# Will this change to a Trainium2 kernel pass its check?

The kernel runs 3 model parts in a row (pythia1b, helium, granmoe) on the 8 cores of one Trainium2 chip. It is written with Tile and Bass and kept as a source tree under src/, which a build step joins into one file. The check builds it, runs it in the instruction-level simulator with the race detector on, and compares the outputs with a reference. The source before the change passes.

## The change

~~~diff
--- a/src/granmoe/body.py
+++ b/src/granmoe/body.py
@@ -32,6 +32,6 @@
     finish.residual(k, 6)
 def late_rows(k):
     p_finish.open_late(k, (5, 0))
-    warm_wide(k, 6, 7, k.a["w_down"][:, 0, :512])
+    warm_wide(k, 6, 3, k.a["w_down"][:, 0, :512])
     k.pieces_late = p_finish.rows_late(k, (5, 0))
 
--- a/src/schedule.py
+++ b/src/schedule.py
@@ -63,6 +63,9 @@
     section.finish("rows_2", k.small["biases"].now())
     section.finish_loads("g_wo")
     section.finish("send_h", k.now("act"))
+    named = set(section.finished)
+    print("UNLISTED", sorted(n for n in k.a.touched if n not in named and not n.startswith("bank")))
+    print("BANKS", {b.number: [(m.sem.name if hasattr(m.sem,'name') else str(m.sem), m.value) for m in b.free] for b in k.banks})
 def forget_first(k):
     k.hid_ready, k.joined = {key: None for key in k.hid_ready}, [None] * 7
     k.mixed = k.folded_early = k.keys_repeated = k.cleared = k.kept = None
~~~

## Review

Nothing has been printed yet beyond the change, which alters the third argument of warm_wide in late_rows from 7 to 3 and adds two print lines in schedule.py. Where is warm_wide defined, and where else in src/ is it called?

~~~text
$ grep -rnE 'warm_wide|late_rows|open_late|rows_late' src
src/schedule.py:33:        section.finish("rows_late", *k.pieces_late)
src/schedule.py:37:    stored(k, "rows_late", store.prompt_late)
src/schedule.py:123:    g_body.late_rows(k)
src/schedule.py:126:    exchange.to_root(k, [*rows, z, from_first_columns(k, "rows_late", *k.pieces_late)])
src/common/warm.py:6:def warm_wide(k, count, bank, moving):
src/common/store.py:15:    _rows(k, k.outs[0][EARLY:HALF, :], k.a["rows_late"])
src/pythia1b/plan.py:42:    ("rows_late", "w1", 32768, (LATE, 2048), BF16, "hdown", "final"),
src/pythia1b/finish.py:36:def open_late(k, banks):
src/pythia1b/finish.py:42:def rows_late(k, banks):
src/pythia1b/finish.py:51:        lane = k.a["rows_late"][:, :OWN].rearrange("p (q j) -> p j q", j=2)[:, j, :]
src/granmoe/body.py:4:from src.common.warm import warm_wide
src/granmoe/body.py:33:def late_rows(k):
src/granmoe/body.py:34:    p_finish.open_late(k, (5, 0))
src/granmoe/body.py:35:    warm_wide(k, 6, 7, k.a["w_down"][:, 0, :512])
src/granmoe/body.py:36:    k.pieces_late = p_finish.rows_late(k, (5, 0))
~~~

The grep showed warm_wide defined at src/common/warm.py line 6 and its one call at src/granmoe/body.py line 35, with open_late and rows_late in src/pythia1b/finish.py. How does warm_wide write its bank, and does it acquire or release a tile?

~~~text
$ cat -n src/common/warm.py | sed -n '1,40p'
1	from src.common.shapes import P
2	def warm(k, count, bank=0):
3	    k.bank(bank)
4	    for _ in range(count):
5	        k.pe.matmul(k.a.f32(bank, P, P), k.a["ident"], k.a["ones"], start=True, stop=True)
6	def warm_wide(k, count, bank, moving):
7	    k.bank(bank)
8	    for _ in range(count):
9	        k.pe.matmul(k.a.f32(bank, P, 512), k.a["ident"], moving, start=True, stop=True)
~~~

The grep placed open_late at line 36 and rows_late at line 42 of src/pythia1b/finish.py. Which banks do these two functions use, and which waits stand on the tensor engine before and after the warm matmuls?

~~~text
$ cat -n src/pythia1b/finish.py | sed -n '1,70p'
1	from src.common.exchange import arrival
2	from src.common.fold import sum_parts
3	from src.common.kit import ALU, take
4	from src.common.shapes import CORES, EARLY, HALF, LATE, OWN, P
5	from src.pythia1b.plan import B_OUT
6	ROWS_OF = {
7	    "b": ((1, slice(64, 128), 0), (2, slice(0, 128), 64)),
8	    "early": ((0, slice(0, 128), 0),),
9	}
10	WIDTH = {"b": HALF, "early": EARLY}
11	def residual(k, part, bank):
12	    k.bank(bank)
13	    k.hold(k.pe, k.small["rest"].now())
14	    out, steps = k.a.f32(bank, P, 2, WIDTH[part]), [(j, *row) for j in range(2) for row in ROWS_OF[part]]
15	    for step in steps:
16	        j, n, rows, at = step
17	        x = k.a["x_own"][rows, n, :].rearrange("p (q j) -> p j q", j=2)[:, j, :]
18	        tokens, last = out[:, j, at : at + rows.stop - rows.start], step == steps[-1]
19	        inst = k.pe.matmul(tokens, x, k.a["ident"][rows, rows], start=step == steps[0], stop=last, skip_group_check=True)
20	    return k.done("pe", inst)
21	def _add(k, part, lane, bank, parts, opened):
22	    bias, own = k.a["bias"][:, B_OUT + lane : B_OUT + lane + 1], k.a["own_" + part][:, lane, :]
23	    k.hold(k.dve, opened)
24	    mark = k.done("dve", k.dve.scalar_tensor_tensor(own, k.a.f32(bank, P, 2, WIDTH[part])[:, lane, :], bias, parts, ALU.add, ALU.add))
25	    if lane == 1:
26	        k.release(bank, mark)
27	    return mark
28	def fold_b(k, lane, bank, opened):
29	    k.hold(k.dve, arrival(k, f"part_b{lane}"))
30	    take(sum_parts(k, k.a[f"recv_b{lane}"]))
31	    return _add(k, "b", lane, bank, k.a["fold_tmp"][:, 0, :HALF], opened)
32	def fold_early(k, bank, opened):
33	    k.hold(k.dve, arrival(k, "part_early"))
34	    take(sum_parts(k, k.a["recv_early"]))
35	    return [_add(k, "early", j, bank, k.a["fold_tmp"][:, 0, j * EARLY : (j + 1) * EARLY], opened) for j in range(2)][-1]
36	def open_late(k, banks):
37	    for j, bank in enumerate(banks):
38	        k.bank(bank)
39	        out, lane = k.a.f32(bank, LATE, P), lambda rows: rows.rearrange("p (q j) -> p j q", j=2)[:, j, :]
40	        k.pe.matmul(out, k.a["ident"][:LATE, :LATE], lane(k.a["x_own"][:LATE, 1, :]), start=True, stop=False, skip_group_check=True)
41	        k.pe.matmul(out, k.a["pick_biases"][:, :LATE], lane(k.a["rows_2"][:3]), start=False, stop=False, skip_group_check=True)
42	def rows_late(k, banks):
43	    k.hold(k.pe, arrival(k, "part_late"))
44	    marks = []
45	    for j, (bank, engine) in enumerate(zip(banks, ("act", "dve"))):
46	        for r in range(CORES):
47	            parts = k.a["recv_late"][:, r, j * LATE : (j + 1) * LATE]
48	            last = k.pe.matmul(k.a.f32(bank, LATE, P), parts, k.a["ident"], start=False, stop=r == CORES - 1, skip_group_check=True)
49	        on, copy = (k.dve, k.dve.tensor_copy) if engine == "dve" else (k.act, k.act.copy)
50	        k.hold(on, k.done("pe", last))
51	        lane = k.a["rows_late"][:, :OWN].rearrange("p (q j) -> p j q", j=2)[:, j, :]
52	        marks.append(k.done(engine, copy(lane, k.a.f32(bank, LATE, P))))
53	        k.release(bank, marks[-1])
54	    return marks
~~~

The change adds three lines to src/schedule.py near line 63, which between them read k.a.touched, section.finished, b.free and m.sem. In what order does schedule.py call the sections around late_rows, and what surrounds the added prints?

~~~text
$ cat -n src/schedule.py | sed -n '1,80p'
1	from src.common import consts, exchange, store, vectors
2	from src.common.exchange import arrival, row_transfer, sent
3	from src.common.kit import take
4	from src.common.shapes import OWN
5	from src.granmoe import body as g_body
6	from src.granmoe import finish as g_finish
7	from src.granmoe import load as g_load
8	from src.granmoe import prepare
9	from src.granmoe import project
10	from src.helium import body as h_body
11	from src.helium import load as h_load
12	from src.pythia1b import load, norm, prompt, second
13	def run(k):
14	    with k.open("constants", ends=("pool",)):
15	        consts.emit(k)
16	        norm.constants(k)
17	        prepare.constants(k)
18	    with k.open("first") as section:
19	        layer_one(k)
20	        layer_two(k)
21	        finish_first(k, section)
22	        store.rows_landed(k, section, "rows_b")
23	    store.prompt_b(k)
24	    with k.open("second") as section:
25	        forget_first(k)
26	        end_of_layer_two(k)
27	        layer_three(k)
28	        store.rows_landed(k, section, "rows_early")
29	        section.finish("rows_h0", k.pieces_h[0])
30	        section.finish("rows_h1", k.pieces_h[1])
31	        section.finish("g_part recv_z", k.part_z)
32	        section.finish("g_rows", k.residual_kept)
33	        section.finish("rows_late", *k.pieces_late)
34	    store.prompt_early(k)
35	    stored(k, "rows_h0", store.helium_0)
36	    stored(k, "rows_h1", store.helium_1)
37	    stored(k, "rows_late", store.prompt_late)
38	    with k.open("final"):
39	        g_finish.fold(k, 1)
40	        exchange.all_sent(k)
41	    store.decoded(k)
42	def finish_first(k, section):
43	    section.finish("hid_b", k.keys_read)
44	    section.finish("h_hid h_root", k.joined[6])
45	    section.finish("w_o w_down recv_x", k.now("pe"))
46	    section.finish("h_down", k.now("pe"), *k.stream.marks("h_down"))
47	    for bank in k.banks[:4]:
48	        section.finish(f"bank{bank.number}", *bank.free)
49	    section.finish("x w_v w_q w_k h_a h_m w_up", k.up_done)
50	    section.finish("w_gate h_up_lo h_up_hi h_in0 h_in1 recv_b0 recv_b1", k.gate_up_done)
51	    section.finish("k_past", k.keys_read)
52	    section.finish("hid_a", k.hid_ready[0, 7])
53	    section.finish("mix_t", k.mixed)
54	    section.finish("own_b", k.folded_b)
55	    section.finish("f_q f_k f_v", k.weights_folded)
56	    section.finish("keys_t", k.keys_repeated)
57	    section.finish("recv_y0 recv_y1", k.h_in_ready[1, 7])
58	    section.finish("y_last", k.kept)
59	    section.finish("v_past v_stage0 v_stage1 v_stage2 v_stage3", k.values_made)
60	    section.finish("recv_z", k.parts_cleared)
61	    section.finish("g_x g_mix", k.cleared)
62	    section.finish("x_own", k.small["rest"].now())
63	    section.finish("rows_2", k.small["biases"].now())
64	    section.finish_loads("g_wo")
65	    section.finish("send_h", k.now("act"))
66	def forget_first(k):
67	    k.hid_ready, k.joined = {key: None for key in k.hid_ready}, [None] * 7
68	    k.mixed = k.folded_early = k.keys_repeated = k.cleared = k.kept = None
69	def stored(k, rows, out):
70	    with k.open(rows) as section:
71	        store.rows_landed(k, section, rows)
72	    out(k)
73	def layer_one(k):
74	    for sp_half, act_half in zip(load.prompt(k, 0), load.prompt(k, 1)):
75	        k.stream.load(k.sp, *sp_half)
76	        k.stream.load(k.act, *act_half)
77	    vectors.load_gains(k)
78	    vectors.load_small(k)
79	    k.stream.feed(load.projections(k) + load.up(k) + load.out(k))
80	    vectors.load_own(k)
~~~

warm_wide calls k.bank, then writes the bank on the tensor engine and releases nothing; open_late opens banks 5 and 0, rows_late accumulates into them. The second half of schedule.py was not shown. What precedes and follows late_rows in layer three?

~~~text
$ cat -n src/schedule.py | sed -n '80,150p'
80	    vectors.load_own(k)
81	    k.stream.feed(g_load.projections(k) + g_load.keys(k))
82	    prompt.projections(k, prompt.front(k))
83	    k.stream.feed(h_load.gate(k) + h_load.up_low(k), k.k_filled)
84	    prompt.attention_and_up(k)
85	    k.hold(k.pool, k.softmax_done)
86	    project.clear(k)
87	    second.up_first_half(k)
88	    k.stream.feed(h_load.up_high(k), k.up_done)
89	    second.down_second_half(k)
90	    second.turn_keys(k)
91	    k.folded_b = [second.gather_half_b(k, lane) for lane in range(2)][-1]
92	    prepare.repeat_keys(k)
93	    second.down_early(k, range(0, 16, 2))
94	    second.send_early(k)
95	    second.turn_half_b(k, second.RESIDUAL_BANK)
96	    halves = [row_transfer(k.a["piece_b"][:, n, :], k.a["rows_b"][:, n]) for n in range(2)]
97	    exchange.to_root(k, [exchange.Job("rows_b", halves, (*k.pieces_b, arrival(k, "y1")))])
98	    k.stream.feed(h_load.down(k) + g_load.output(k), arrival(k, "y1"), sent(k, "y1"), sent(k, "part_early"))
99	    project.keep_residual(k)
100	    prepare.load_library(k)
101	    h_body.squares(k, 0)
102	    h_body.squares(k, 1)
103	def layer_two(k):
104	    h_body.inputs(k)
105	    exchange.signal(k, "read", k.kept, *k.squared, k.h_in_ready[1, 7])
106	    h_body.gate_and_up(k)
107	    k.stream.feed(g_load.values(k), k.folded_early, k.h_in_ready[1, 7], *k.squared, k.kept, k.keys_read, sent(k, "rows_b"))
108	    prepare.sort_values(k)
109	    exchange.signal(k, "gated", k.gate_up_done)
110	    prepare.clear_parts(k)
111	    h_body.down_first(k)
112	    exchange.gather(k, "x", k.a["send_x"], k.a["recv_x"], k.shared, arrival(k, "read"))
113	    early = exchange.Job("rows_early", [row_transfer(k.a["piece_early"], k.a["rows_early"])], (k.piece_early, arrival(k, "gated")))
114	    exchange.to_root(k, [early])
115	def end_of_layer_two(k):
116	    take(h_body.down_lane(k, 0))
117	    h_body.send_lane(k, 0)
118	def layer_three(k):
119	    lane_1 = h_body.down_lane(k, 1)
120	    take(lane_1, 2)
121	    g_body.decode(k, lane_1)
122	    second.send_late(k, k.late_parts, arrival(k, "gated"))
123	    g_body.late_rows(k)
124	    z = exchange.Job("z", [(lambda rank: k.a["recv_z"][:, rank, :], k.a["g_part"])], (k.part_z,), from_root=False)
125	    rows = [from_first_columns(k, f"rows_h{n}", k.pieces_h[n]) for n in range(2)]
126	    exchange.to_root(k, [*rows, z, from_first_columns(k, "rows_late", *k.pieces_late)])
127	def from_first_columns(k, rows, *ready):
128	    return exchange.Job(rows, [row_transfer(k.a[rows][:, :OWN], k.a[rows])], ready, from_root=False)
~~~

Around late_rows, only lines 32 to 36 of body.py have been printed. Which banks do the functions of src/granmoe/body.py use before late_rows, in particular bank 3, bank 6 and bank 7?

~~~text
$ cat -n src/granmoe/body.py | sed -n '1,60p'
1	from src.common.fold import to_rows
2	from src.common.kit import take
3	from src.common.shapes import OWN
4	from src.common.warm import warm_wide
5	from src.granmoe import attend, finish, project
6	from src.helium import body as h_body
7	from src.helium import finish as h_finish
8	from src.pythia1b import finish as p_finish
9	from src.pythia1b import second
10	FILL = 2
11	def decode(k, lane_1):
12	    k.act.preload_act_table_set("natural_log_exp_and_others")
13	    late, lane_0 = second.down_late(k, (0, 1, 2, 3)), h_finish.fold_on_dve(k, 0)
14	    squared = project.inputs(k, 6)
15	    take(lane_1)
16	    h_body.send_lane(k, 1)
17	    project.root(k, 4, squared)
18	    projected = project.products(k, 5)
19	    take(late, FILL)
20	    project.keep(k, 5, projected)
21	    scored = attend.scores(k, 4)
22	    powers = attend.powers(k, 4, attend.top(k, 4, scored))
23	    take(late)
24	    k.late_parts = k.now("act")
25	    take(lane_0)
26	    folded = h_finish.fold(k, 1, 0)
27	    attend.sums(k, (6, 5), powers)
28	    halves = [(slice(96 * n, 96 * n + 96), k.a[f"rows_h{n}"][:, :OWN]) for n in range(2)]
29	    k.pieces_h = to_rows(k, k.a["own_h"], halves, 2, ("act", "dve"), folded, k.folded_h)
30	    mixed = attend.mix(k, 1)
31	    k.part_z = attend.output(k, 4, mixed)
32	    finish.residual(k, 6)
33	def late_rows(k):
34	    p_finish.open_late(k, (5, 0))
35	    warm_wide(k, 6, 7, k.a["w_down"][:, 0, :512])
36	    k.pieces_late = p_finish.rows_late(k, (5, 0))
~~~

Hazards that the change could open are bank 3 still live or released without order, k.bank(3) waiting on a mark that comes later, and attributes missing for the prints. Where are bank, release, touched, finished and free defined and used in src/?

~~~text
$ grep -rnE 'def bank|def release|\.banks|\.free\b|touched|finished|\.sem\b|class ' src
src/schedule.py:47:    for bank in k.banks[:4]:
src/schedule.py:48:        section.finish(f"bank{bank.number}", *bank.free)
src/common/kit.py:7:class Kit:
src/common/kit.py:13:        self.banks = [Bank(b) for b in range(8)]
src/common/kit.py:32:    def bank(self, number):
src/common/kit.py:33:        self.hold(self.pe, *self.banks[number].free)
src/common/kit.py:34:        self.banks[number].free = ()
src/common/kit.py:35:    def release(self, number, *marks):
src/common/kit.py:36:        self.banks[number].free += marks
src/common/arena.py:10:class Buffer:
src/common/arena.py:20:class Arena:
src/common/arena.py:31:        self.tensors, self.touched = {}, set()
src/common/arena.py:33:        self.touched.add(name)
src/common/arena.py:43:        self.touched.add(f"bank{bank}")
src/common/arena.py:47:        self.touched.add(f"bank{bank}")
src/common/stream.py:3:class Stream:
src/common/order.py:3:class Mark(NamedTuple):
src/common/order.py:7:class Count:
src/common/order.py:9:        self.k, self.sem, self.step, self.value = k, k.tc.alloc_semaphore(name), step, 0
src/common/order.py:11:        inst.then_inc(self.sem, self.step)
src/common/order.py:15:        return Mark(self.sem, self.value, self.k.section.name)
src/common/order.py:16:class Bank:
src/common/order.py:18:        self.number, self.free = number, ()
src/common/order.py:19:class Past(dict):
src/common/order.py:22:class Section:
src/common/order.py:24:        self.k, self.name, self.ends, self.finished = k, name, ends, {}
src/common/order.py:27:            self.finished[name] = marks
src/common/order.py:30:            self.finished[name] = self.k.stream.marks(name)
src/common/order.py:37:        for bank in k.banks:
src/common/order.py:38:            bank.free = ()
src/common/order.py:39:        k.a.touched.clear()
src/common/order.py:58:        lists = {(m.sem, m.value): [] for marks in self.finished.values() for m in marks}
src/common/order.py:59:        free = {f"bank{b.number}": b.free for b in k.banks}
src/common/order.py:60:        for name in sorted(k.a.touched):
src/common/order.py:61:            marks = self.finished.get(name) or free.get(name) or ends
src/common/order.py:63:                assert mark.section == self.name, f"{name}: finished at a mark of section {mark.section}"
src/common/order.py:64:                lists.setdefault((mark.sem, mark.value), []).append(k.a.whole(name))
src/common/order.py:67:                lists.setdefault((c.sem, c.value), [])
src/common/order.py:74:        key = (id(engine), id(mark.sem))
src/common/order.py:76:            engine.wait_ge(mark.sem, mark.value)
(46 lines in all)
~~~

The grep answered that k.bank holds the tensor engine on Bank.free and empties it, release appends, and both touched and finished exist, so the prints find their names. How does Section open, close and choose the end mark of each bank in src/common/order.py?

~~~text
$ cat -n src/common/order.py | sed -n '1,80p'
1	from typing import NamedTuple
2	ENGINES = ("pe", "act", "dve", "pool", "sp")
3	class Mark(NamedTuple):
4	    sem: object
5	    value: int
6	    section: str | None
7	class Count:
8	    def __init__(self, k, name, step=1):
9	        self.k, self.sem, self.step, self.value = k, k.tc.alloc_semaphore(name), step, 0
10	    def mark(self, inst):
11	        inst.then_inc(self.sem, self.step)
12	        self.value += self.step
13	        return self.now()
14	    def now(self):
15	        return Mark(self.sem, self.value, self.k.section.name)
16	class Bank:
17	    def __init__(self, number):
18	        self.number, self.free = number, ()
19	class Past(dict):
20	    def __missing__(self, name):
21	        return None
22	class Section:
23	    def __init__(self, k, name, ends):
24	        self.k, self.name, self.ends, self.finished = k, name, ends, {}
25	    def finish(self, names, *marks):
26	        for name in names.split():
27	            self.finished[name] = marks
28	    def finish_loads(self, names):
29	        for name in names.split():
30	            self.finished[name] = self.k.stream.marks(name)
31	    def __enter__(self):
32	        k = self.k
33	        assert k.section is None
34	        k.section, k.seen = self, {}
35	        for count in k.all_counts():
36	            count.value = 0
37	        for bank in k.banks:
38	            bank.free = ()
39	        k.a.touched.clear()
40	        k.loaded = Past()
41	        self.done = {}
42	        k.tc.no_sync_barrier()
43	        self.critical = k.tc.tile_critical(name=self.name, done=self.done)
44	        self.critical.__enter__()
45	        return self
46	    def __exit__(self, kind, value, trace):
47	        k = self.k
48	        if kind is None:
49	            self.list_done()
50	        k.section = None
51	        stop = self.critical.__exit__(kind, value, trace)
52	        if kind is None:
53	            k.tc.no_sync_barrier()
54	        return stop
55	    def list_done(self):
56	        k = self.k
57	        ends = [k.counts[name].now() for name in self.ends if k.counts[name].value]
58	        lists = {(m.sem, m.value): [] for marks in self.finished.values() for m in marks}
59	        free = {f"bank{b.number}": b.free for b in k.banks}
60	        for name in sorted(k.a.touched):
61	            marks = self.finished.get(name) or free.get(name) or ends
62	            for mark in marks:
63	                assert mark.section == self.name, f"{name}: finished at a mark of section {mark.section}"
64	                lists.setdefault((mark.sem, mark.value), []).append(k.a.whole(name))
65	        for c in k.all_counts():
66	            if c.value:
67	                lists.setdefault((c.sem, c.value), [])
68	        self.done.update(lists)
69	def hold(k, engine, marks):
70	    for mark in marks:
71	        if mark is None:
72	            continue
73	        assert mark.section in (None, k.section.name), f"a mark of section {mark.section} is waited for in {k.section.name}"
74	        key = (id(engine), id(mark.sem))
75	        if k.seen.get(key, 0) < mark.value:
76	            engine.wait_ge(mark.sem, mark.value)
77	            k.seen[key] = mark.value
~~~

order.py showed that a touched bank without finish or free marks ends at the nonzero counts named in the section's ends. body.py passes banks 0 to 3 to second.down_late; bank 7 is named there only in warm_wide's call at line 35. In helium/body.py, which functions write and keep bank 3?

~~~text
$ cat -n src/helium/body.py | sed -n '1,60p'
1	from src.common import exchange
2	from src.common.exchange import arrival, sent
3	from src.common.fold import to_rows
4	from src.common.shapes import EARLY
5	from src.helium import down, gate_up, norm
6	from src.pythia1b import finish
7	DOWN_BANKS = (0, 1, 2, 3)
8	EARLY_BANK, ROOT_BANK = 1, 7
9	LAST_BANK = 7
10	def squares(k, lane):
11	    norm.squares(k, lane, sent(k, "part_b0"), sent(k, "part_b1"))
12	def inputs(k):
13	    k.h_in_ready = {}
14	    for lane in range(2):
15	        norm.scale_input(k, lane)
16	    norm.add_squares(k)
17	def gate_and_up(k):
18	    k.joined, k.gated = [None] * 7, [None] * 7
19	    k.act.preload_act_table_set("natural_log_exp_and_others")
20	    opened = finish.residual(k, "early", EARLY_BANK)
21	    filled = gate_up.together(k, (0, 1, 2))
22	    k.folded_early = finish.fold_early(k, EARLY_BANK, opened)
23	    norm.root(k, ROOT_BANK)
24	    k.act.preload_act_table_set("silu_and_others")
25	    gate_up.scale(k, 0, filled)
26	    gate_up.scale(k, 1, filled)
27	    for f in range(4):
28	        gate_up.join(k, f)
29	        gate_up.scale(k, f + 2, filled if f == 0 else gate_up.single(k, f + 2))
30	    early_rows(k)
31	    gate_up.join(k, 4)
32	    gate_up.join(k, 5)
33	    gate_up.scale(k, 6, gate_up.single(k, 6))
34	    gate_up.join(k, 6)
35	    k.gate_up_done = k.now("pe")
36	def early_rows(k):
37	    (k.piece_early,) = to_rows(k, k.a["own_early"], [(slice(0, EARLY), k.a["piece_early"])], EARLY_BANK, ("act",), k.folded_early)
38	def down_first(k):
39	    for d in range(3):
40	        down.product(k, d, DOWN_BANKS[d], range(6))
41	    for d in range(8):
42	        bank = LAST_BANK if d == 7 else DOWN_BANKS[d % 4]
43	        down.keep_part(k, d, bank, down.product(k, d, bank, range(6, 7) if d < 3 else range(7)), "act")
44	def down_lane(k, lane):
45	    for n, d in enumerate(range(8 + lane, 16, 2)):
46	        bank = DOWN_BANKS[n % 4]
47	        down.keep_part(k, d, bank, down.product(k, d, bank, range(7)), "dve" if n % 2 else "act")
48	        yield
49	def send_lane(k, lane):
50	    send = exchange.lane_of(k.a["send_h"], lane)
51	    exchange.scatter(k, f"part_h{lane}", send, k.a[f"recv_h{lane}"], k.now("act"), k.now("dve"), arrival(k, "gated"))
~~~

Bank 3 is a DOWN_BANK of helium and the fourth bank of down_late. attend.py takes bank numbers as arguments from body.py lines 21 to 31. Does any of its functions touch a bank beyond the number passed, such as bank plus a lane?

~~~text
$ cat -n src/granmoe/attend.py | sed -n '1,80p'
1	from concourse import bass_isa, mybir
2	from src.common.kit import ACT, ALU
3	from src.common.shapes import P
4	from src.granmoe.config import LANES, NEW, PADDED, PAIRS, ROWS, SCORE_SCALE, SEQS
5	def rows_of(lane):
6	    return ROWS if lane < LANES - 1 else NEW + 1
7	def scores(k, bank):
8	    k.bank(bank)
9	    k.hold(k.pe, k.q_ready)
10	    out = k.a.f32(bank, P, LANES, 48)
11	    for lane in range(LANES):
12	        if lane == LANES - 1:
13	            k.hold(k.pe, k.key_ready)
14	        for pair in range(PAIRS):
15	            q = k.a["g_q"][:, pair, :, :].rearrange("p a g -> p (a g)")
16	            keys = k.a["keys_t"][:, pair, ROWS * lane : ROWS * lane + P]
17	            last = k.pe.matmul(out[:, lane, 4 * pair : 4 * pair + 4], keys, q, start=True, stop=True)
18	    return k.done("pe", last)
19	def top(k, bank, scored):
20	    out, top = k.a.f32(bank, P, LANES, 48), k.a["g_top"]
21	    k.hold(k.dve, scored)
22	    over_lanes = k.dve.tensor_reduce(top[:, 0, :], out.rearrange("p l n -> p n l"), axis=mybir.AxisListType.X, op=ALU.max)
23	    k.hold(k.pool, k.done("dve", over_lanes))
24	    return k.done("pool", k.pool.partition_all_reduce(top[:, 1, :], top[:, 0, :], P, bass_isa.ReduceOp.max))
25	def powers(k, bank, found):
26	    out, diff = k.a.f32(bank, P, LANES, 48), k.a["g_diff"]
27	    k.hold(k.dve, found)
28	    every = k.a["g_top"][:, 1, :].unsqueeze(1).broadcast_to([P, LANES, 48])
29	    subtracted = k.done("dve", k.dve.tensor_tensor(diff, out, every, ALU.subtract))
30	    k.release(bank, subtracted)
31	    k.hold(k.act, subtracted)
32	    return k.done("act", k.act.activation(k.a["g_p"], diff, ACT.Exp, scale=SCORE_SCALE))
33	def sums(k, banks, powers):
34	    for bank in banks:
35	        k.bank(bank)
36	    k.hold(k.pe, powers)
37	    p, total, new = k.a["g_p"], k.a.f32(banks[0], P, 48), k.a.f32(banks[1], P, 48)
38	    for lane in range(LANES):
39	        rows = rows_of(lane)
40	        last = k.pe.matmul(total, k.a["ones"][:rows, :], p[:rows, lane, :], start=lane == 0, stop=lane == LANES - 1)
41	    summed = k.done("pe", last)
42	    weighed = k.done("pe", k.pe.matmul(new, k.a["pick_new"], p[: NEW + 1, LANES - 1, :], start=True, stop=True))
43	    tmp = k.a["g_tmp"]
44	    k.hold(k.dve, summed)
45	    k.settle("dve", k.dve.reciprocal(tmp[:, 0, :], total))
46	    k.dve.tensor_tensor(tmp[:, 0, :], tmp[:, 0, :], k.a["parity"].rearrange("p r a g -> p (r a g)"), ALU.mult)
47	    k.hold(k.dve, weighed)
48	    v = k.a["g_v"].unsqueeze(2).broadcast_to([P, SEQS, 2])
49	    both = k.dve.tensor_tensor(tmp[:, 1, :].rearrange("p (t g) -> p t g", g=2), new.rearrange("p (t g) -> p t g", g=2), v, ALU.mult)
50	    ready = k.done("dve", both)
51	    for bank in banks:
52	        k.release(bank, ready)
53	def mix(k, bank):
54	    k.bank(bank)
55	    out, p = k.a.f32(bank, P, 48), k.a["g_p"]
56	    for pair in range(PAIRS):
57	        for lane in range(LANES):
58	            v, weights = k.a["v_past"][:, lane, P * pair : P * (pair + 1)], p[:ROWS, lane, 4 * pair : 4 * pair + 4]
59	            last = k.pe.matmul(out[:, 4 * pair : 4 * pair + 4], v, weights, start=lane == 0, stop=lane == LANES - 1)
60	    tmp = k.a["g_tmp"]
61	    k.hold(k.dve, k.done("pe", last), k.now("dve"))
62	    added = k.settle("dve", k.dve.tensor_tensor(tmp[:, 2, :], tmp[:, 1, :], out, ALU.add))
63	    k.release(bank, added)
64	    mixed = k.a["g_mix"][:, :PAIRS].rearrange("p r a g -> p (r a g)")
65	    return k.done("dve", k.dve.tensor_tensor(mixed, tmp[:, 2, :], tmp[:, 0, :], ALU.mult))
66	def output(k, bank, mixed):
67	    k.bank(bank)
68	    k.hold(k.pe, mixed, *k.stream.marks("g_wo"))
69	    out = k.a.f32(bank, P, 256)
70	    for i in range(4):
71	        for g in range(2):
72	            weights = k.a["g_mix"][:, :, :, g].rearrange("p r a -> p (r a)")
73	            rows, w = out[PADDED * i : PADDED * (i + 1), :], k.a["g_wo"][:, g, 256 * i : 256 * i + 256]
74	            last = k.pe.matmul(rows, weights, w, start=g == 0, stop=g == 1)
75	    k.hold(k.act, k.done("pe", last))
76	    kept = k.done("act", k.act.copy(k.a["g_part"], out))
77	    k.release(bank, kept)
78	    return kept
~~~

body.py line 29 passes bank 2 with two halves to to_rows, whose code is in src/common/fold.py. Does to_rows use bank 2 alone, or also bank 3?

~~~text
$ cat -n src/common/fold.py | sed -n '1,50p'
1	from src.common.kit import ALU
2	from src.common.shapes import CORES, P
3	def add_parts(k, out, recv):
4	    for r in range(CORES):
5	        last = k.pe.matmul(out, k.a["ident"], recv[:, r, :], start=False, stop=r == CORES - 1, skip_group_check=True)
6	    return k.done("pe", last)
7	def sum_parts(k, recv):
8	    width = recv.shape[-1]
9	    tmp = k.a["fold_tmp"][:, :, :width]
10	    pairs = recv.rearrange("p (q r) t -> p q r t", r=2)
11	    k.hold(k.dve, k.now("dve"))
12	    yield k.settle("dve", k.dve.tensor_tensor(tmp, pairs[:, 0], pairs[:, 1], ALU.add))
13	    for q in range(2, CORES // 2):
14	        yield k.settle("dve", k.dve.tensor_tensor(tmp, tmp, pairs[:, q], ALU.add))
15	    yield k.settle("dve", k.dve.tensor_tensor(tmp[:, 0, :], tmp[:, 0, :], tmp[:, 1, :], ALU.add))
16	def to_rows(k, own, pieces, bank, engines, *ready):
17	    n, one = pieces[0][0].stop - pieces[0][0].start, len(set(engines)) == 1
18	    banks = [bank if one else bank + m for m in range(len(pieces))]
19	    for b in set(banks):
20	        k.bank(b)
21	    k.hold(k.pe, *ready)
22	    outs = [k.a.bf16(bank, n, len(pieces), 2, P)[:, m] if one else k.a.bf16(banks[m], n, 2, P) for m in range(len(pieces))]
23	    turned, marks = [], []
24	    for (tokens, _), out in zip(pieces, outs):
25	        for j in range(2):
26	            last = k.pe.transpose(out[:, j, :], own[:, j, tokens], k.a["ident"])
27	        turned.append(k.done("pe", last))
28	    for m, (_, piece) in enumerate(pieces):
29	        on, copy = (k.dve, k.dve.tensor_copy) if engines[m] == "dve" else (k.act, k.act.copy)
30	        k.hold(on, turned[-1 if one else m])
31	        marks.append(k.done(engines[m], copy(piece.rearrange("p (q j) -> p j q", j=2), outs[m])))
32	    for b in set(banks):
33	        k.release(b, marks[-1] if one else marks[banks.index(b)])
34	    return marks
~~~

fold.py lines 18 to 33 showed that to_rows with engines act and dve uses banks 2 and 3, released by the act and dve copies. Does the check accept warm_wide on bank 3, given the to_rows release and the section's end counts?

## Verdict

1. The change moves six warm matmuls in section second from bank 7 to bank 3, and prints in finish_first.
2. Data race on bank 3: its last users before the warm matmuls are down_lane, down_late's fourth round and to_rows, which with engines act and dve takes banks 2 and 3 (fold.py line 18). The dve copy to rows_h1 reads bank 3, and fold.py line 33 releases the bank on that copy's mark. warm_wide calls k.bank(3), which passes that mark to hold. attend.output already held the tensor engine on mixed, a later dve count, so the mark is covered and order.py line 75 skips the wait. Closed.
3. Deadlock: that mark belongs to a dve copy traced earlier, so no cycle arises. Closed.
4. Wrong values: nothing reads bank 3 after the warm matmuls; rows_late uses banks 5 and 0, final uses bank 1. Closed.
5. Section end: bank 3 has no free mark left, so order.py line 61 gives it the final pe, act and dve counts; the pe count follows the warm matmuls because rows_late marks its last matmul. Closed.
6. Prints: the attributes exist in kit.py, order.py and arena.py, and list_done reads bank marks alike. Likely harmless.
7. The bank 3 race weighs most, and it comes out ordered.

Forecast: passes.

## The check

~~~text
tile_stack_pythia1b_helium_granmoe.py: 42 modules, 1699 lines
Relative error of output 0 in the simulator: 4.123e-03
Relative error of output 1 in the simulator: 4.885e-03
Relative error of output 2 in the simulator: 4.939e-03
1 passed
~~~

## What the pass rests on

The check passed with relative errors 4.123e-03, 4.885e-03 and 4.939e-03, so the lines read were consistent with a safe bank 3; a pass does not show why. Does the run fail when the warm matmuls follow to_rows at once and no longer hold on bank 3's release?

Bank 3 is safe because the tensor engine waits for the dve copy of bank 3 into rows_h1 before the warm matmuls. The hold on mixed in attend.output, a later dve count, gives this; k.bank(3) in warm_wide then finds the mark from to_rows already covered, and order.py line 75 skips its wait. Dropping k.bank(3) alone would leave that hold, so the patch also moves the warm matmuls ahead of attend.mix. The tensor engine should then overwrite bank 3 while the dve copy still has to read it, with nothing ordering the two.

~~~diff
--- a/src/common/warm.py
+++ b/src/common/warm.py
@@ -4,7 +4,7 @@
     for _ in range(count):
         k.pe.matmul(k.a.f32(bank, P, P), k.a["ident"], k.a["ones"], start=True, stop=True)
 def warm_wide(k, count, bank, moving):
-    k.bank(bank)
+    k.banks[bank].free = ()
     for _ in range(count):
         k.pe.matmul(k.a.f32(bank, P, 512), k.a["ident"], moving, start=True, stop=True)
 
--- a/src/granmoe/body.py
+++ b/src/granmoe/body.py
@@ -27,11 +27,11 @@
     attend.sums(k, (6, 5), powers)
     halves = [(slice(96 * n, 96 * n + 96), k.a[f"rows_h{n}"][:, :OWN]) for n in range(2)]
     k.pieces_h = to_rows(k, k.a["own_h"], halves, 2, ("act", "dve"), folded, k.folded_h)
+    warm_wide(k, 6, 3, k.a["w_down"][:, 0, :512])
     mixed = attend.mix(k, 1)
     k.part_z = attend.output(k, 4, mixed)
     finish.residual(k, 6)
 def late_rows(k):
     p_finish.open_late(k, (5, 0))
-    warm_wide(k, 6, 3, k.a["w_down"][:, 0, :512])
     k.pieces_late = p_finish.rows_late(k, (5, 0))
 
~~~

Data race: the race detector should report a RaceCondition on bank3 between a tensor-engine matmul of warm_wide and the dve tensor_copy of to_rows into rows_h1.

~~~text
tile_stack_pythia1b_helium_granmoe.py: 42 modules, 1699 lines
E   concourse.bass_interp.WorkerRaceCondition: Worker process crashed during simulation: 1 (exit code 1), 2 (exit code 1), 3 (exit code 1), 4 (exit code 1), 5 (exit code 1), 6 (exit code 1), 7 (exit code 1), 8 (exit code 1)
E   Worker 1 raised bass_rust.PsumBankConflict: PSUM bank conflict (core 0): DVE READ(bank3) and the earlier PE WRITE(bank3) both use PSUM bank 3, partitions 0-31, and nothing orders them: the earlier instruction is PE instruction #1591 and engine DVE is only synchronized with PE instructions through #1588. Two engines may not access one 2048-byte PSUM bank within the same 32-partition quadrant at the same time, reads included and whether or not their bytes overlap (here partitions 0-127 on PE and 0-95 on DVE): the bank is one single-ported RAM per partition and the hardware does not arbitrate. On trn2 the NEFF runs to completion and NRT reports TRAINIUM_NC_ERROR_TYPE_PSUM_COLLISION (NRT_EXEC_COMPLETED_WITH_ERR, code 1004), a colliding read can return corrupted data and a colliding Activation or DVE write is mostly dropped; measured for every pairing of a PE write, an Activation read or write and a DVE read or write in one block, clean across quadrants and across banks. Order the two with a semaphore wait, or put them on different banks. (neuron-cc's scheduler fences such pairs, in a
E   Prior Instruction I-4377 :  PE Matmult out=[dt.float32@bank3_set:[[512, 128], [1, 512]]] in=[dt.bfloat16@timed_kernel/w_down_184_set:[[16384, 128], [1, 512]], dt.bfloat16@timed_kernel/ident_97_set:[[128, 128], [1, 128]]] start_tensor_calc=True stop_tensor_calc=True tile_size=(128, 128) tile_position=(0, 0)  layer=timed_kernel
E   Current Instruction I-4374 : DVE TensorCopy wait:S[count_pe]>=126 out=[dt.bfloat16@timed_kernel/rows_h1_4363_set:[[2048, 96], [1, 2], [2, 128]]] in=[dt.bfloat16@bank3_set:[[1024, 96], [1, 256]]]  update:S[count_dve]++1 layer=timed_kernel
E   Prior WRITE AP: PhysicalAccessPattern(ap=[[512, 128], [1, 512]], offset=0, dtype=dt.float32, dynamic_ap_info=None, memref='bank3', memsetref='bank3_set', shape_register=None, bass_ap=None)
E   Current READ AP: PhysicalAccessPattern(ap=[[1024, 96], [1, 256]], offset=0, dtype=dt.bfloat16, dynamic_ap_info=None, memref='bank3', memsetref='bank3_set', shape_register=None, bass_ap=None)
E   Prior Instruction Traceback:
E     File "test_sim_stack_pythia1b_helium_granmoe.py", line 1161, in test_tile_stack_pythia1b_helium_granmoe
E       _rtest()
E     File "test_sim_stack_pythia1b_helium_granmoe.py", line 867, in test_tile_stack_pythia1b_helium_granmoe
E       _ret = tile_stack_pythia1b_helium_granmoe_kernel(tc, ins, outs)
E     File "src/main.py:23, in tile_stack_pythia1b_helium_granmoe_kernel
E       schedule__run(k)
E     File "src/schedule.py:27, in schedule__run
E       schedule__layer_three(k)
E     File "src/schedule.py:124, in schedule__layer_three
E       granmoe_body__decode(k, lane_1)
E     File "src/granmoe/body.py:30, in granmoe_body__decode
E       common_warm__warm_wide(k, 6, 3, k.a["w_down"][:, 0, :512])
E     File "src/common/warm.py:9, in common_warm__warm_wide
E       k.pe.matmul(k.a.f32(bank, common_shapes__P, 512), k.a["ident"], moving, start=True, stop=True)
E   Current Instruction Traceback:
E     File "test_sim_stack_pythia1b_helium_granmoe.py", line 1161, in test_tile_stack_pythia1b_helium_granmoe
E       _rtest()
E     File "test_sim_stack_pythia1b_helium_granmoe.py", line 867, in test_tile_stack_pythia1b_helium_granmoe
E       _ret = tile_stack_pythia1b_helium_granmoe_kernel(tc, ins, outs)
E     File "src/main.py:23, in tile_stack_pythia1b_helium_granmoe_kernel
E       schedule__run(k)
E     File "src/schedule.py:27, in schedule__run
E       schedule__layer_three(k)
E     File "src/schedule.py:124, in schedule__layer_three
E       granmoe_body__decode(k, lane_1)
E     File "src/granmoe/body.py:29, in granmoe_body__decode
E       k.pieces_h = common_fold__to_rows(k, k.a["own_h"], halves, 2, ("act", "dve"), folded, k.folded_h)
E     File "src/common/fold.py:31, in common_fold__to_rows
E       marks.append(k.done(engines[m], copy(piece.rearrange("p (q j) -> p j q", j=2), outs[m])))
E   (The other workers' errors are in this exception's `raised`, and on stderr.)
1 failed
~~~

## Why

In src/common/fold.py, to_rows puts its second piece in bank 3, a dve copy takes it to rows_h1, and that copy's mark frees the bank. In the version that passed, attend.output's hold on mixed, a later dve count, precedes warm_wide, so k.bank(3) finds that mark covered and hold in src/common/order.py issues no further wait. The broken run emptied the bank's marks and moved the matmuls ahead of that hold; worker 1 raised PsumBankConflict on bank 3 between a warm_wide matmul and the copy. Both edits came together, so the run does not isolate either.

In section second of these runs, matmuls issued after a copy made there out of their bank passed where the tensor engine had first waited for that copy's count or a later one, and failed where it had not.

Read before the verdict: src/common/warm.py:1-40, src/pythia1b/finish.py:1-70, src/schedule.py:1-80, src/schedule.py:80-150, src/granmoe/body.py:1-60, src/common/order.py:1-80, src/helium/body.py:1-60, src/granmoe/attend.py:1-80, src/common/fold.py:1-50.
